# Will this change to a Trainium2 kernel pass its check?

The kernel runs 3 model parts in a row (mamba780, stable3, mt5d) on the 8 cores of one Trainium2 chip. It is written with Tile and Bass and kept as a source tree under src/, which a build step joins into one file. The check builds it, runs it in the instruction-level simulator with the race detector on, and compares the outputs with a reference. The source before the change passes.

## The change

~~~diff
--- a/src/schedule.py
+++ b/src/schedule.py
@@ -107,6 +107,7 @@
         softmax.weights(g, s, at, 2)
         nc.sync.wait_ge(g.pe.sem, at.scored)
         t_load.rows(g, ins, "mem", t.mem)
+        t_load.out_weights(g, ins, "w_o", t.wo)
         values.values(g, s, at, v_loads, 0)
         values.values(g, s, at, v_loads, 1)
         values.new_weights(g, s, at)
@@ -131,7 +132,7 @@
     with g.section("own attention"):
         t_norm.norm(g, t, at, t.x, 0)
         nc.sync.wait_ge(g.pe.sem, g.pe.n)
-        t_load.out_weights(g, ins, "w_o", t.wo)
+        s_load.rest_weights(g, s, ins, at.pid)
         for name, tile in (("w_gate", t.wg), ("w_up", t.wu)):
             t_load.rows(g, ins, name, tile)
         own_attention.projections(g, t, at)
@@ -145,7 +146,6 @@
     with g.section("cross attention"):
         halves = add_out.add_out(g, t, at, t.every1, t.wo, t.x, t.x1)
         nc.sync.wait_ge(g.pe.sem, at.added)
-        rest = s_load.rest_weights(g, s, ins, at.pid)
         t_load.out_weights(g, ins, "w_co", t.wco)
         t_load.rows(g, ins, "w_down", t.wd)
         t_norm.norm(g, t, at, t.x1, 1, halves)
@@ -153,7 +153,6 @@
         t_norm.spread(g, t, at)
         t_norm.queries(g, t, at, q, 3)
         cross_attention.scores(g, t, at)
-        nc.tensor.wait_ge(*rest[0])
         done = out.multiply(g, s, s.wo_rest, 2, mid)
         cross_attention.softmax(g, t, at)
         cross_attention.mix(g, t, at)
--- a/src/stable3/load.py
+++ b/src/stable3/load.py
@@ -25,8 +25,8 @@
     g.stream.load(p.wo_head, p.wo_head[:], rows[:, :, bass.ds(pid * c.HEAD_OUT, c.HEAD_OUT)])
 def rest_weights(g, p, ins, pid):
     rows = ins["stable3_w_o"].rearrange("(k p) c -> p k c", p=c.HEAD)
-    return [g.stream.load(p.wo_rest, p.wo_rest[:, :, :c.MID_OUT], rows[:, :, bass.ds(pid * c.MID_OUT + 768, c.MID_OUT)]),
-            g.stream.load(p.wo_rest, p.wo_rest[:, :, c.MID_OUT:], rows[:, :, bass.ds(pid * c.TAIL_OUT + c.INNER, c.TAIL_OUT)])]
+    g.stream.load(p.wo_rest, p.wo_rest[:, :, :c.MID_OUT], rows[:, :, bass.ds(pid * c.MID_OUT + 768, c.MID_OUT)])
+    g.stream.load(p.wo_rest, p.wo_rest[:, :, c.MID_OUT:], rows[:, :, bass.ds(pid * c.TAIL_OUT + c.INNER, c.TAIL_OUT)])
 def residual(g, p, y0, pid):
     flat = y0[32:].rearrange("p r c -> p (r c)")
     return g.stream.vectors("s_own", g.nc.gpsimd, [
~~~

## Review

The change moves the load of w_o into t.wo ahead of values.values, moves s_load.rest_weights into own attention, and drops the wait nc.tensor.wait_ge(*rest[0]) before out.multiply. What stands around these three places in lines 80 to 159 of src/schedule.py?

~~~text
$ cat -n src/schedule.py | sed -n '80,159p'
80	        project.project(g, s, at)
81	        v_loads = s_load.cache(g, s.v, ins["stable3_v_past"], range(8))
82	        nc.sync.wait_ge(*own)
83	        nc.sync.wait_ge(g.pe.sem, at.h_read)
84	        v_loads += s_load.cache(g, s.v, ins["stable3_v_past"], range(8, 12))
85	        s_load.head_weights(g, s, ins, at.pid)
86	        for names, tiles in ((("w_q", "w_k", "w_v"), (t.wq, t.wk, t.wv)), (("w_ck", "w_cv", "w_cq"), (t.wck, t.wcv, t.wcq))):
87	            t_load.heads(g, ins, at.pid, names, tiles)
88	        values.clear(g, s, at)
89	        project.turn(g, s, at)
90	        project.product(g, s, at)
91	        queries.queries(g, s, at)
92	        scores.scores(g, s, at, 0)
93	        scored = [at.scored]
94	        project.spread(g, s, at)
95	        softmax.new_scores(g, s, at)
96	        scores.rows(g, s, at, 0, scored[0])
97	        scores.scores(g, s, at, 1)
98	        scored.append(at.scored)
99	        scores.scores(g, s, at, 2)
100	        softmax.powers(g, s, at, 0)
101	        scores.rows(g, s, at, 1, scored[1])
102	        softmax.weights(g, s, at, 0)
103	        softmax.powers(g, s, at, 1)
104	        scores.rows(g, s, at, 2, at.scored)
105	        softmax.weights(g, s, at, 1)
106	        softmax.powers(g, s, at, 2)
107	        softmax.weights(g, s, at, 2)
108	        nc.sync.wait_ge(g.pe.sem, at.scored)
109	        t_load.rows(g, ins, "mem", t.mem)
110	        values.values(g, s, at, v_loads, 0)
111	        values.values(g, s, at, v_loads, 1)
112	        values.new_weights(g, s, at)
113	        values.values(g, s, at, v_loads, 2)
114	        values.finish(g, s, at)
115	    x.gather(s.every[:, :32 * sc.B].rearrange("p (r h b) -> p r h b", r=8, h=sc.HEADS), s.mix[:], "R p h b -> S p R h b")
116	    src = source.Source(g, t)
117	    with g.section("source"):
118	        prepare.prepare(g, t)
119	        src.turn("ADADAD")
120	    with g.section("head out"):
121	        span = slice(0, sc.HEAD_OUT)
122	        out.add(g, s.y_head, s.x_head, 2, span, out.multiply(g, s, s.wo_head, 2, span))
123	    x.gather(t.x[:], s.y_head[:], "R p c -> S p R c")
124	    with g.section("source keys"):
125	        src.keys(0)
126	        src.keys(1)
127	    return src
128	def decoder(g, s, t, at, x, ins, outs, src):
129	    nc = g.nc
130	    every1, every2 = (e[:].rearrange("p (r t) -> p r t", r=8) for e in (t.every1, t.every2))
131	    with g.section("own attention"):
132	        t_norm.norm(g, t, at, t.x, 0)
133	        nc.sync.wait_ge(g.pe.sem, g.pe.n)
134	        t_load.out_weights(g, ins, "w_o", t.wo)
135	        for name, tile in (("w_gate", t.wg), ("w_up", t.wu)):
136	            t_load.rows(g, ins, name, tile)
137	        own_attention.projections(g, t, at)
138	        own_attention.scores(g, t, at)
139	        src.values()
140	        own_attention.mix(g, t, at)
141	    x.gather(every1, t.mix[:], "R p t -> S p R t")
142	    with g.section("clock a"):
143	        warm(g, 7, 13)
144	    mid, tail = slice(0, sc.MID_OUT), slice(sc.MID_OUT, sc.REST_OUT)
145	    with g.section("cross attention"):
146	        halves = add_out.add_out(g, t, at, t.every1, t.wo, t.x, t.x1)
147	        nc.sync.wait_ge(g.pe.sem, at.added)
148	        rest = s_load.rest_weights(g, s, ins, at.pid)
149	        t_load.out_weights(g, ins, "w_co", t.wco)
150	        t_load.rows(g, ins, "w_down", t.wd)
151	        t_norm.norm(g, t, at, t.x1, 1, halves)
152	        q = t_norm.project(g, t, at, t.wcq, 3)
153	        t_norm.spread(g, t, at)
154	        t_norm.queries(g, t, at, q, 3)
155	        cross_attention.scores(g, t, at)
156	        nc.tensor.wait_ge(*rest[0])
157	        done = out.multiply(g, s, s.wo_rest, 2, mid)
158	        cross_attention.softmax(g, t, at)
159	        cross_attention.mix(g, t, at)
~~~

Lines 109, 133-134 and 147-156 show the old order: w_o after a wait on all of g.pe.n, rest_weights after at.added. Open hazards: t.wo bytes shared with a live tile, wo_rest bytes shared likewise, wo_rest read without its wait, and queue order. The tiles of the change are named in src/schedule.py, but lines 80-159 do not show how memory is placed. Which files exist in src, so that the file holding offsets and the one holding the stream class can be found?

~~~text
$ wc -l src/*
    1 src/NAME
  206 src/build.py
   31 src/common/arena.py
   10 src/common/clock.py
   29 src/common/consts.py
   12 src/common/exchange.py
    9 src/common/memory.py
   16 src/common/norms.py
    9 src/common/pipeline.py
   33 src/common/section.py
   13 src/common/softmax.py
   28 src/common/stream.py
    3 src/common/tables.py
   22 src/common/vectors.py
   33 src/main.py
   10 src/mamba780/config.py
   55 src/mamba780/conv.py
   35 src/mamba780/decay.py
   17 src/mamba780/finish.py
   20 src/mamba780/gate.py
   35 src/mamba780/links.py
   28 src/mamba780/load.py
   34 src/mamba780/mix.py
   31 src/mamba780/norm.py
   35 src/mamba780/plan.py
   20 src/mt5d/add_out.py
   13 src/mt5d/config.py
   55 src/mt5d/cross_attention.py
   43 src/mt5d/forward.py
   19 src/mt5d/load.py
   50 src/mt5d/norm.py
   57 src/mt5d/own_attention.py
   36 src/mt5d/plan.py
   12 src/mt5d/prepare.py
   37 src/mt5d/source.py
  190 src/schedule.py
   27 src/stable3/config.py
   25 src/stable3/keys.py
   36 src/stable3/load.py
   18 src/stable3/masks.py
   48 src/stable3/norm.py
   13 src/stable3/out.py
   42 src/stable3/plan.py
   49 src/stable3/project.py
   24 src/stable3/queries.py
   29 src/stable3/scores.py
   39 src/stable3/softmax.py
   48 src/stable3/values.py
 1685 total
~~~

The listing shows src/stable3/plan.py, src/mt5d/plan.py and src/common/stream.py. In which regions does src/stable3/plan.py put its tiles, and which lie together?

~~~text
$ cat -n src/stable3/plan.py | sed -n '1,42p'
1	from src.common.arena import BF16, F32
2	from src.stable3 import config as c
3	class Plan:
4	    def __init__(self, r):
5	        def take(region, name, shape, dtype):
6	            tensor = region.take("s_" + name, shape, dtype)
7	            setattr(self, name, tensor)
8	        keys, values, first, second, third = (x.again() for x in (r.keys, r.values, r.first, r.second, r.third))
9	        self.k = [keys.take(f"s_k{i}", [128, c.IN_TILE * c.ROW], BF16) for i in range(c.PAIRS // c.IN_TILE)]
10	        self.v = [values.take(f"s_v{i}", [128, c.IN_TILE * c.ROW], BF16) for i in range(c.PAIRS // c.IN_TILE)]
11	        self.w = [third.take(f"s_w{i}", [128, 3, c.GROUP, c.OWN], BF16) for i in range(c.KT // c.GROUP)]
12	        take(first, "wo_head", [c.HEAD, 32, c.HEAD_OUT], BF16)
13	        take(first, "wo_rest", [c.HEAD, 32, c.REST_OUT], BF16)
14	        take(r.values.again(49920), "h", [128, c.D], BF16)
15	        take(second, "every", [c.HEAD, 32 * c.B + 32], BF16)
16	        for name, shape, dtype in (
17	            ("gb", [128, 2, c.KT], BF16), ("gain", [128, 2, c.KT], F32), ("turn", [c.B, 2, 2 * c.ROT], BF16),
18	            ("sums", [128, 3], F32), ("weights", [128, 3], F32), ("mean", [128, 1], F32), ("sq", [128, 2], F32), ("var", [128, 1], F32), ("mean2", [128, 1], F32),
19	            ("log", [128, 1], F32), ("rstd", [128, 1], F32),
20	            ("ht", [128, c.KT, c.B], BF16), ("q", [c.B, c.HEADS, 2 * c.PAD + c.HEAD], BF16), ("k_new", [c.B, c.HEADS, c.HEAD], BF16), ("straight", [c.B, 2, c.HEADS, 2 * c.ROT], F32), ("swap", [c.B, 2, c.HEADS, 2, c.ROT], F32), ("k_raw", [c.B, c.HEADS, c.HEAD], F32),
21	            ("v_new", [c.B, c.OWN], BF16), ("s_new", [c.B, c.HEADS], F32),
22	            ("new", [128, c.THIRDS], F32), ("top", [128, c.THIRDS], F32), ("shift_by", [128, c.THIRDS], F32), ("total", [128, c.THIRDS], F32),
23	            ("p_new", [128, c.THIRDS], F32), ("inverse", [128, c.THIRDS], F32),
24	            ("by_seq", [c.B, 2, 16], F32),
25	            ("third", [c.B, c.THIRDS], F32),
26	            ("by_pair", [128, 16, 2], F32),
27	            ("by_head", [128, 2, 2], F32),
28	            ("by_side", [128, 2], F32),
29	            ("x_head", [c.B, c.HEAD_OUT], BF16), ("x_rest", [c.B, c.REST_OUT], BF16),
30	        ):
31	            take(r.rest, name, shape, dtype)
32	        work = r.third.again()
33	        for name, shape, dtype in (
34	            ("product", [c.B, c.HEADS, c.HEAD], F32), ("s_spread", [c.B, 2, 2, 16, 2], F32), ("qb", [128, 12, c.HEADS, c.B], BF16),
35	            ("mask", [128, c.LOW, 2, 16], F32), ("st", [128, c.THIRDS, c.SPAN], F32), ("e", [128, c.THIRDS, c.SPAN], BF16), ("p", [128, c.THIRDS, c.SPAN], BF16),
36	            ("pb", [128, c.THIRDS, c.LOW, c.IN_THIRD, 2 * c.HEADS], BF16), ("p_spread", [128, c.THIRDS, 32], F32),
37	            ("new_diag", [c.B, c.HEADS, c.B], BF16), ("mix", [c.HEAD, c.HEADS, c.B], BF16),
38	            ("y_head", [c.B, c.HEAD_OUT], BF16), ("y_rest", [c.B, c.REST_OUT], BF16),
39	        ):
40	            take(work, name, shape, dtype)
41	        self.spare = work
42	        self.gaps = [second, first, r.rest]
~~~

Stable3 lines 8-15 and 32 show wo_head and wo_rest opening the first region, k in keys, v in values, w and the work tiles in third. Where does src/mt5d/plan.py put wo, mem and the weights among these regions?

~~~text
$ cat -n src/mt5d/plan.py | sed -n '1,36p'
1	from src.common.arena import BF16, F32
2	from src.mt5d import config as c
3	class Plan:
4	    def __init__(self, r, spare, gaps):
5	        def take(region, name, shape, dtype):
6	            setattr(self, name, region.take("t_" + name, shape, dtype))
7	        for region, names in zip(gaps, (("wq", "wk"), ("wv", "wck", "wcv"), ("wcq",))):
8	            for name in names:
9	                take(region, name, [128, c.KT, c.OWN if name.endswith("v") else c.QK], BF16)
10	        keys, values = r.keys.again(), r.values.again()
11	        for name, shape in (
12	            ("mem", [128, c.MT, c.D]), ("wo", [c.OWN, 8, c.D]), ("wco", [c.OWN, 8, c.D]),
13	            ("wg", [128, c.KT, c.HID]), ("wu", [128, c.KT, c.HID]), ("wd", [128, c.HT, c.D]),
14	            ("x", [c.T, 8, c.OWN]), ("every1", [c.OWN, 8 * c.T]), ("every2", [c.OWN, 8 * c.T]),
15	            ("every3", [c.T, 8, c.OWN]), ("last", [c.T, 8, c.OWN]), ("rests", [c.T, 8, 224]),
16	        ):
17	            take(keys, name, shape, BF16)
18	        for name, shape in (
19	            ("qt", [128, 2, c.T]),
20	            ("v", [c.T, 2, c.OWN]),
21	            ("cv", [128, c.MT, 2, c.OWN]),
22	            ("hide", [c.T, 2, c.T]),
23	        ):
24	            take(spare, name, shape, BF16)
25	        for name, shape, dtype in (
26	            ("junk", [c.T, c.D], BF16), ("ssq", [c.T, 1], F32), ("log", [c.T, 1], F32), ("rstd", [c.T, 1], F32), ("rdiag", [c.T, c.T], F32),
27	            ("rb", [128, c.T], F32), ("xt", [128, c.KT, c.T], BF16), ("kt", [128, c.T], BF16),
28	            ("top", [c.T, 2], F32), ("tops", [c.T, 4], F32), ("bias", [c.T, 2], F32), ("total", [c.T, 2], F32), ("totals", [c.T, 4], F32), ("inverse", [c.T, 2], F32),
29	            ("e", [c.T, 2, c.T], BF16), ("p", [c.T, 2, c.T], BF16), ("pt", [c.T, 2 * c.T], BF16), ("mix", [c.OWN, c.T], BF16),
30	            ("mt", [128, c.KT, c.MEM], BF16), ("ckt", [128, c.MEM], BF16), ("ce", [c.T, 2, c.MEM], BF16), ("cp", [c.T, 2, c.MEM], BF16),
31	            ("cpt", [128, 2, c.MT * c.T], BF16), ("cmix", [c.OWN, c.T], BF16),
32	            ("x1", [c.T, c.D], BF16), ("x2", [c.T, c.D], BF16), ("x2_own", [c.T, c.OWN], BF16),
33	            ("gate", [128, c.HT, c.T], F32), ("act", [128, c.HT, c.T], F32), ("up", [128, c.HT, c.T], F32), ("hid", [128, c.HT, c.T], BF16),
34	            ("parts", [c.T, 8, c.OWN], BF16), ("y", [c.T, c.OWN], BF16),
35	        ):
36	            take(values, name, shape, dtype)
~~~

Mt5d lines 10-17 put mem, wo, wco, wg, wu, wd in keys, over s.k of stable3 line 9. How does src/common/arena.py place the tiles of a region?

~~~text
$ cat -n src/common/arena.py | sed -n '1,31p'
1	from concourse import mybir
2	from src.common import memory
3	BF16, F32 = mybir.dt.bfloat16, mybir.dt.float32
4	BYTES = {BF16: 2, F32: 4}
5	class Region:
6	    def __init__(self, arena, start, end):
7	        self.arena, self.start, self.end, self.at = arena, start, end, start
8	    def again(self, skip=0):
9	        return Region(self.arena, self.start + skip, self.end)
10	    def take(self, name, shape, dtype, owner=None):
11	        count = BYTES[dtype]
12	        for n in shape[1:]:
13	            count *= n
14	        at = (self.at + 31) // 32 * 32
15	        assert at + count <= self.end, f"{name}: {at + count - self.end} bytes too many"
16	        self.at = at + count
17	        tensor = self.arena.nc.alloc_sbuf_tensor_at(name, list(shape), dtype, offset=self.arena.base + at)
18	        if owner is not None:
19	            owner.append(tensor)
20	        return tensor
21	class Arena:
22	    def __init__(self, nc, stack):
23	        self.nc = nc
24	        slab = stack.enter_context(nc.sbuf_tensor("arena", [128, memory.SIZE], mybir.dt.uint8))
25	        self.base = nc.lookup_mloc(slab).addr
26	        for name, (start, end) in memory.SPANS.items():
27	            setattr(self, name, Region(self, start, end))
28	        self.pairs = [nc.alloc_psum_tensor(f"pair{i}", [128, 1024], F32) for i in range(4)]
29	    def bank(self, i, dtype=F32):
30	        span = self.pairs[i // 2][:, 512 * (i % 2):512 * (i % 2) + 512]
31	        return span if dtype is F32 else span.bitcast(dtype)
~~~

Arena lines 8-20 place tiles in order inside a span and again() restarts at the span's start, so tiles of different phases overlap. Whether out.multiply waits for wo_rest depends on how a load is ordered with its readers. What semaphores and orders does src/common/stream.py give to load and vectors?

~~~text
$ cat -n src/common/stream.py | sed -n '1,28p'
1	DEPTH = 8
2	class Stream:
3	    def __init__(self, tc):
4	        self.tc, self.nc = tc, tc.nc
5	        self.ring = [tc.alloc_semaphore(f"load{i}") for i in range(DEPTH)]
6	        self.counts, self.issued, self.done = [0] * DEPTH, 0, None
7	        self.flight = DEPTH
8	    def enter(self, done):
9	        self.counts, self.done = [0] * DEPTH, done
10	    def load(self, tensor, out, source):
11	        slot = self.issued % DEPTH
12	        sem = self.ring[slot]
13	        if self.counts[slot]:
14	            self.nc.sync.wait_ge(sem, self.counts[slot])
15	        before = (self.issued - self.flight) % DEPTH
16	        if self.flight < DEPTH and self.counts[before]:
17	            self.nc.sync.wait_ge(self.ring[before], self.counts[before])
18	        self.nc.sync.dma_start(out=out, in_=source).then_inc(sem, 16)
19	        self.issued += 1
20	        self.counts[slot] += 16
21	        self.done[(sem, self.counts[slot])] = [tensor[:]]
22	        return sem, self.counts[slot]
23	    def vectors(self, name, engine, loads, *sources):
24	        sem, count = self.tc.alloc_semaphore(name), 16 * len(loads)
25	        for _, out, source in loads:
26	            engine.dma_start(out=out, in_=source).then_inc(sem, 16)
27	        self.done[(sem, count)] = [t[:] for t in {id(t): t for t in [*sources, *(t for t, _, _ in loads)]}.values()]
28	        return sem, count
~~~

Stream lines 1-22 show a ring of eight semaphores; each load waits on nc.sync for its slot's old count, if the slot has one in this section, and registers a done entry for its tensor. How does src/common/section.py use done entries and reset counts?

~~~text
$ cat -n src/common/section.py | sed -n '1,33p'
1	class Count:
2	    def __init__(self, tc, name):
3	        self.sem, self.n = tc.alloc_semaphore(name), 0
4	    def up(self, instruction):
5	        instruction.then_inc(self.sem, 1)
6	        self.n += 1
7	        return self.n
8	class Program:
9	    def __init__(self, tc, arena, consts, vectors, stream):
10	        self.tc, self.nc, self.arena, self.consts, self.vectors, self.stream = tc, tc.nc, arena, consts, vectors, stream
11	        self.pe, self.act, self.dve, self.pool = (Count(tc, n) for n in ("pe", "act", "dve", "pool"))
12	        self.open = None
13	    def section(self, name):
14	        return Section(self, name)
15	    def finished(self, *tensors):
16	        for count in (self.pe, self.act, self.dve, self.pool):
17	            if count.n:
18	                self.open.done.setdefault((count.sem, count.n), []).extend(t[:] for t in tensors)
19	class Section:
20	    def __init__(self, program, name):
21	        self.program, self.done = program, {}
22	        self.guard = program.tc.tile_critical(name=name, done=self.done)
23	    def __enter__(self):
24	        p = self.program
25	        for count in (p.pe, p.act, p.dve, p.pool):
26	            count.n = 0
27	        p.open = self
28	        p.stream.enter(self.done)
29	        self.guard.__enter__()
30	        return self
31	    def __exit__(self, *error):
32	        self.program.open = None
33	        return self.guard.__exit__(*error)
~~~

Section lines 20-29 hand done to tile_critical and reset the four counts and the ring per section, so readers of another section depend on done. What pages in docs/ explain the done argument, and when an engine waits for a done pair?

~~~text
$ grep -rnE 'done=|done pair|`done`' docs
(library or docs, not printed)
~~~

The grep pointed to docs/trainium-docs/programming-models/02-tile.md lines 118-160 on critical sections with done. What do those lines say of waits at a section's entry, of memory read by a body, and of a tile under several keys?

~~~text
$ cat -n docs/trainium-docs/programming-models/02-tile.md | sed -n '117,166p'
(library or docs, not printed)
~~~

Lines 151-160 show that Tile orders a body's instructions after earlier uses of their tensors, and line 118 that it does not order a body's own instructions against each other. Line 157 of src/schedule.py calls out.multiply on wo_rest. Does src/stable3/out.py list the weight tile in done by g.finished?

~~~text
$ cat -n src/stable3/out.py | sed -n '1,13p'
1	from concourse import mybir
2	from src.common.pipeline import accumulate
3	from src.stable3 import config as c
4	Alu = mybir.AluOpType
5	def multiply(g, p, weights, bank, cols):
6	    ps = g.arena.bank(bank)[:, :cols.stop - cols.start]
7	    done = accumulate(g, ps, ((p.every[:, c.B * i:c.B * i + 128], weights[:, i, cols]) for i in range(32)))
8	    g.finished(p.every, weights, g.arena.pairs[bank // 2])
9	    return done
10	def add(g, y, x, bank, cols, done):
11	    g.nc.vector.wait_ge(g.pe.sem, done)
12	    g.dve.up(g.nc.vector.tensor_tensor(y[:, cols], g.arena.bank(bank)[:c.B, :cols.stop - cols.start], x[:, cols], Alu.add))
13	    g.finished(y, x, g.arena.pairs[bank // 2])
~~~

wo_rest is read in section cross attention, so line 153 of the Tile page covers that read after the new load in own attention. The load of wo now shares one body with the reads of s.k in scores.scores. In src/stable3/scores.py, which engine reads s.k, and does at.scored mark the last read of its tiles?

~~~text
$ cat -n src/stable3/scores.py | sed -n '1,29p'
1	from src.stable3 import config as c
2	def scores(g, p, at, n):
3	    nc, pe, dve = g.nc, g.pe, g.dve
4	    banks = g.arena.pairs[n % 2]
5	    for ready in at.qb.values():
6	        nc.tensor.wait_ge(*ready)
7	    if n == 1:
8	        nc.tensor.wait_ge(g.act.sem, at.k_raw)
9	    elif n == 2:
10	        nc.tensor.wait_ge(dve.sem, at.st[0])
11	    for i in range(c.IN_THIRD):
12	        pair = c.IN_THIRD * n + i
13	        tile, done = p.k[pair // c.IN_TILE], 0
14	        for j, (first, shifts) in enumerate(c.CUTS):
15	            count, chunk, col = len(shifts), 128 * (5 * (pair % c.IN_TILE) + j), 64 * i + 8 * first
16	            last = nc.tensor.matmul(banks[:, col:col + 8 * count], tile[:, chunk:chunk + 128], p.qb[:, done:done + count, :, 2 * pair:2 * pair + 2],
17	                                    start=(i % 8, j) == (0, 0), stop=(i % 8, j) == (7, 4), skip_group_check=True)
18	            done += count
19	    at.scored = pe.up(last)
20	    g.finished(p.qb, *p.k[2 * n:2 * n + 2], banks)
21	def rows(g, p, at, n, scored):
22	    nc, pe, dve = g.nc, g.pe, g.dve
23	    banks = g.arena.pairs[n % 2]
24	    nc.vector.wait_ge(pe.sem, scored)
25	    for quarter in range(4):
26	        quad = slice(32 * quarter, 32 * quarter + 32)
27	        src = banks[quad, :].rearrange("p (i s a l q) -> p q a s i l", s=c.LOW, a=2, l=2, q=2)[:, quarter // 2, quarter % 2]
28	        at.st[n] = dve.up(nc.vector.transpose(p.st[quad, n, :], src))
29	    g.finished(p.st, banks)
~~~

scores.py lines 11-20 read k on nc.tensor in order and up pe at the last matmul. The wo loads now stand ahead of values.values, on the ring behind the v_loads, so tensor waits on the v_loads tickets matter. How does src/stable3/values.py wait on these tickets and on which engine?

~~~text
$ cat -n src/stable3/values.py | sed -n '1,48p'
1	from concourse import mybir
2	from src.stable3 import config as c
3	Alu = mybir.AluOpType
4	def clear(g, p, at):
5	    nc, pe, pool = g.nc, g.pe, g.pool
6	    nc.gpsimd.wait_ge(pe.sem, at.qkv)
7	    at.pb_zero = pool.up(nc.gpsimd.memset(p.pb[:], 0.0))
8	    pool.up(nc.gpsimd.memset(p.every[:, 32 * c.B:], 0.0))
9	    g.finished(p.pb, p.every)
10	def new_weights(g, p, at):
11	    nc, k, pe, dve = g.nc, g.consts, g.pe, g.dve
12	    shape = [128, c.THIRDS, 32]
13	    nc.vector.wait_ge(dve.sem, at.p_new)
14	    pairs = p.by_pair[:].rearrange("p i q -> p (i q)").unsqueeze(1).to_broadcast(shape)
15	    spread = dve.up(nc.vector.tensor_tensor(p.p_spread[:], pairs, p.p_new[:].unsqueeze(2).to_broadcast(shape), Alu.mult))
16	    nc.tensor.wait_ge(dve.sem, spread)
17	    ps = g.arena.bank(6)[:c.B, :c.HEADS]
18	    done = pe.up(nc.tensor.matmul(ps, p.p_spread[:].rearrange("p n i -> p (n i)"), p.by_head[:].rearrange("p a l -> p (a l)"), start=True, stop=True))
19	    nc.vector.wait_ge(pe.sem, done)
20	    shape = [c.B, c.HEADS, c.B]
21	    at.new_diag = dve.up(nc.vector.tensor_tensor(p.new_diag[:], k.ident32[:c.B, :c.B].unsqueeze(1).to_broadcast(shape), ps.unsqueeze(2).to_broadcast(shape), Alu.mult))
22	    g.finished(p.p_spread, p.by_pair, p.p_new, p.by_head, p.new_diag, k.ident32, g.arena.pairs[3])
23	def values(g, p, at, tickets, n):
24	    nc, pe, dve = g.nc, g.pe, g.dve
25	    mix = g.arena.bank(5)[:, :c.HEADS * c.B].rearrange("p (h b) -> p b h", h=c.HEADS)
26	    nc.tensor.wait_ge(dve.sem, at.pb[n])
27	    for i in range(c.IN_THIRD):
28	        pair = c.IN_THIRD * n + i
29	        if pair % c.IN_LOAD == 0:
30	            nc.tensor.wait_ge(*tickets[pair // c.IN_LOAD])
31	        tile = p.v[pair // c.IN_TILE]
32	        for s in range(c.LOW):
33	            first, edge = c.ROW * (pair % c.IN_TILE) + c.HEAD * s, (pair % c.IN_LOAD, s) == (c.IN_LOAD - 1, c.LOW - 1)
34	            cols = c.HEAD if edge else 128
35	            last = nc.tensor.matmul(mix[:cols, 2 * pair:2 * pair + 2, :], tile[:, first:first + cols], p.pb[:, n, s, i, :],
36	                                    start=(pair, s) == (0, 0), stop=False, skip_group_check=True)
37	    pe.up(last)
38	    g.finished(p.pb, *p.v[2 * n:2 * n + 2], g.arena.pairs[2])
39	def finish(g, p, at):
40	    nc, pe, act, dve = g.nc, g.pe, g.act, g.dve
41	    mix = g.arena.bank(5)[:c.HEAD, :c.HEADS * c.B].rearrange("p (h b) -> p h b", h=c.HEADS)
42	    nc.tensor.wait_ge(dve.sem, at.new_diag)
43	    for h in range(c.HEADS):
44	        last = nc.tensor.matmul(mix[:, h, :], p.v_new[:, c.HEAD * h:c.HEAD * h + c.HEAD], p.new_diag[:, h, :], start=False, stop=h == 3, skip_group_check=True)
45	    done = pe.up(last)
46	    nc.vector.wait_ge(pe.sem, done)
47	    dve.up(nc.vector.tensor_copy(p.mix[:], mix))
48	    g.finished(p.v_new, p.new_diag, p.mix, g.arena.pairs[2])
~~~

v_loads is waited on in values.py line 30, and at.scored is set in scores.py line 19.

## Verdict

1. The change issues w_o in attention behind mem, issues rest_weights in own attention, and drops the tensor wait on rest[0].
2. wo lies in keys behind mem, over s.k. scores.py lines 11-20 read the k tiles on tensor; schedule line 108 makes sync wait for the third scores' count, which comes last.
3. wo_rest lies in first behind wo_head. The mt5d tiles in first come behind it. Tile page line 154 orders aliases (tensors that alloc_sbuf_tensor_at put on common bytes under different names) at section edges.
4. The dropped wait was needed while load and read shared a body. The load is now in own attention; stream.py line 21 lists both parts in done, so Tile adds the wait for both in cross attention. out.py line 8 keeps wo_rest listed there.
5. Ring: stream.py lines 13-14 wait for the slot's old count before another increment, so values.py line 30 keeps its meaning. The loads need nothing from later sections, so no cycle is seen.
6. The risk that weighs most is step 4, closed by the Tile page. The pipeline helpers were not read. Result: likely passes.

Forecast: passes.

## The check

~~~text
tile_stack_mamba780_stable3_mt5d.py: 46 modules, 1525 lines
Relative error of output 0 in the simulator: 3.768e-03
Relative error of output 1 in the simulator: 4.823e-03
Relative error of output 2 in the simulator: 7.770e-03
1 passed
~~~

## What the pass rests on

The changed kernel passed, with relative errors 3.768e-03, 4.823e-03 and 7.770e-03; that alone does not show why. The patch puts rest_weights back into cross attention while the tensor wait stays dropped. Does the section edge between load and read carry the order of wo_rest?

The loads of wo_rest now stand in own attention and the read of its mid columns (line 157 before the change) in cross attention, so Tile makes the first read wait for both ring counts that stream.py lists in done. With the loads back in the body of cross attention behind at.added, Tile adds no wait between them and out.multiply. The tensor engine should then read wo_rest with nothing ordering it after the two loads: a data race, or a read of bytes last written through an earlier tensor of the first region.

~~~diff
--- a/src/schedule.py
+++ b/src/schedule.py
@@ -132,7 +132,6 @@
     with g.section("own attention"):
         t_norm.norm(g, t, at, t.x, 0)
         nc.sync.wait_ge(g.pe.sem, g.pe.n)
-        s_load.rest_weights(g, s, ins, at.pid)
         for name, tile in (("w_gate", t.wg), ("w_up", t.wu)):
             t_load.rows(g, ins, name, tile)
         own_attention.projections(g, t, at)
@@ -146,6 +145,7 @@
     with g.section("cross attention"):
         halves = add_out.add_out(g, t, at, t.every1, t.wo, t.x, t.x1)
         nc.sync.wait_ge(g.pe.sem, at.added)
+        s_load.rest_weights(g, s, ins, at.pid)
         t_load.out_weights(g, ins, "w_co", t.wco)
         t_load.rows(g, ins, "w_down", t.wd)
         t_norm.norm(g, t, at, t.x1, 1, halves)
~~~

The build should succeed and the run should fail on s_wo_rest in the matmuls of out.multiply, likely with a potentially conflicting read against a mamba780 tile of the first region, else with RaceCondition.

~~~text
tile_stack_mamba780_stable3_mt5d.py: 46 modules, 1525 lines
E   concourse.bass_interp.WorkerRaceCondition: Worker process crashed during simulation: 1 (exit code 1), 2 (exit code 1), 3 (exit code 1), 4 (exit code 1), 5 (exit code 1), 6 (exit code 1), 7 (exit code 1), 8 (exit code 1)
E   Worker 1 raised bass_rust.RaceCondition: Single-core race (core 0)
E   READ(timed_kernel/s_wo_rest_173) without proper synchronization with prior op WRITE(timed_kernel/s_wo_rest_173) that updates load5 to 128, but this READ only waited on load5 >= 112. The prior op is SDMA packets on HWDGE queue of SP (qSPDynamicHW) engines 0,1,2,3,4,5,6,7,8,9,10,11,12,13,14,15 (#72 on engine 0).
E   Prior Instruction I-2601 :  SP DMACopy wait:S[load5]>=112 out=[dt.bfloat16@timed_kernel/s_wo_rest_173_set:[[7168, 80], [224, 32], [1, 96]], R64[SP_bcreg0_lo:SP_bcreg0_hi]] in=[dt.bfloat16@stable3_w_o_set:R[SP_tmp_3600][[2560, 80], [204800, 32], [1, 96]], R64[SP_bcreg0_lo:SP_bcreg0_hi]] queue=qSPDynamicHW mode=Copy oob_is_err=True cce_op=AluOpType.bypass single_packet=False ant_dge_precooked=True  update:S[load5]+=16 layer=timed_kernel
E   Current Instruction I-2648 :  PE Matmult out=[dt.float32@pair1_set:[[1024, 128], [1, 96]]] in=[dt.bfloat16@timed_kernel/s_wo_rest_173_set:[[7168, 80], [1, 96]], dt.bfloat16@timed_kernel/s_every_175_set:[[3104, 80], [1, 128]]] start_tensor_calc=True stop_tensor_calc=False tile_size=(128, 128) tile_position=(0, 0)  layer=timed_kernel
E   Prior WRITE AP: PhysicalAccessPattern(ap=[[7168, 80], [224, 32], [1, 96]], offset=0, dtype=dt.bfloat16, dynamic_ap_info=None, memref='timed_kernel/s_wo_rest_173', memsetref='timed_kernel/s_wo_rest_173_set', shape_register=None, bass_ap=None)
E   Current READ AP: PhysicalAccessPattern(ap=[[7168, 80], [1, 96]], offset=0, dtype=dt.bfloat16, dynamic_ap_info=None, memref='timed_kernel/s_wo_rest_173', memsetref='timed_kernel/s_wo_rest_173_set', shape_register=None, bass_ap=None)
E   Shadow view of prior WRITE:2710
E   Shadow view of current READ:2717
E   Prior Instruction Traceback:
E     File "test_sim_stack_mamba780_stable3_mt5d.py", line 1161, in test_tile_stack_mamba780_stable3_mt5d
E       _rtest()
E     File "test_sim_stack_mamba780_stable3_mt5d.py", line 867, in test_tile_stack_mamba780_stable3_mt5d
E       _ret = tile_stack_mamba780_stable3_mt5d_kernel(tc, ins, outs)
E     File "src/main.py:33, in tile_stack_mamba780_stable3_mt5d_kernel
E       schedule__run(g, m, s, t, common_exchange__Exchange(cc), ins, outs)
E     File "src/schedule.py:189, in schedule__run
E       schedule__decoder(g, s, t, at, x, ins, outs, src)
E     File "src/schedule.py:148, in schedule__decoder
E       stable3_load__rest_weights(g, s, ins, at.pid)
E     File "src/stable3/load.py:28, in stable3_load__rest_weights
E       g.stream.load(p.wo_rest, p.wo_rest[:, :, :stable3_config__MID_OUT], rows[:, :, stable3_load__bass.ds(pid * stable3_config__MID_OUT + 768, stable3_config__MID_OUT)])
E     File "src/common/stream.py:18, in load
E       self.nc.sync.dma_start(out=out, in_=source).then_inc(sem, 16)
E   Current Instruction Traceback:
E     File "test_sim_stack_mamba780_stable3_mt5d.py", line 1161, in test_tile_stack_mamba780_stable3_mt5d
E       _rtest()
E     File "test_sim_stack_mamba780_stable3_mt5d.py", line 867, in test_tile_stack_mamba780_stable3_mt5d
E       _ret = tile_stack_mamba780_stable3_mt5d_kernel(tc, ins, outs)
E     File "src/main.py:33, in tile_stack_mamba780_stable3_mt5d_kernel
E       schedule__run(g, m, s, t, common_exchange__Exchange(cc), ins, outs)
E     File "src/schedule.py:189, in schedule__run
E       schedule__decoder(g, s, t, at, x, ins, outs, src)
E     File "src/schedule.py:156, in schedule__decoder
E       done = stable3_out__multiply(g, s, s.wo_rest, 2, mid)
E     File "src/stable3/out.py:7, in stable3_out__multiply
E       done = common_pipeline__accumulate(g, ps, ((p.every[:, stable3_config__B * i:stable3_config__B * i + 128], weights[:, i, cols]) for i in range(32)))
E     File "src/common/pipeline.py:4, in common_pipeline__accumulate
E       last = g.nc.tensor.matmul(out, left, right, start=start and i == 0, stop=stop and i == len(terms) - 1)
E   caused by RuntimeError: in instruction I-2648: OpDebugInfo(OpDebugInfoData { op_name: None, tensorizer_id: None, filename: Some("tile_stack_mamba780_stable3_mt5d.py"), lineno: Some(291), bass_funcname: Some("common_pipeline__accumulate"), kernel_name: Some("test_tile_stack_mamba780_stable3_mt5d:timed_kernel"), 
E   (The other workers' errors are in this exception's `raised`, and on stderr.)
1 failed
~~~

## Why

In the changed kernel, own attention loads `s.wo_rest` and `out.multiply` first reads it in cross attention. `src/common/stream.py` line 21 lists the tile in the section's `done` under each load's count. Per `02-tile.md`, Tile adds no waits between a body's own instructions; with `done=`, code behind the section that depends on what the body did with a listed tile waits for the listed value, and listing true values is the kernel's part. With the loads back in cross attention, the run raised RaceCondition: the matmul's read had waited only for `load5` >= 112, while the first load raises it to 128. The runs do not isolate the `t.wo` load.

For the first part of `s.wo_rest`, load and read in one section held with a tensor wait on the load's ticket and raced without it; a load listed in an earlier section's `done` held.

Read before the verdict: src/schedule.py:80-159, src/stable3/plan.py:1-42, src/mt5d/plan.py:1-36, src/common/arena.py:1-31, src/common/stream.py:1-28, src/common/section.py:1-33, docs/trainium-docs/programming-models/02-tile.md:117-166, src/stable3/out.py:1-13, src/stable3/scores.py:1-29, src/stable3/values.py:1-48.
